# Will this change to a Trainium2 kernel pass its check?

The kernel runs 3 model parts in a row (w2v, aftf, olmo1) on the 8 cores of one Trainium2 chip. It is written with Tile and Bass and kept as a source tree under src/, which a build step joins into one file. The check builds it, runs it in the instruction-level simulator with the race detector on, and compares the outputs with a reference. The source before the change passes.

## The change

~~~diff
--- a/src/w2v/attend.py
+++ b/src/w2v/attend.py
@@ -7,42 +7,43 @@
 from src.w2v.mixing import Mixing
 from src.w2v.qkv import Heads, Projection
 ENTER = [
-    *(("C", 0), ("X", 0), ("N", 0, "p"), ("W", 0), ("C", 1), ("X", 1), ("C", 2), ("N", 1, "d"), ("T", 0), ("B",), ("X", 2), ("W", 1), ("T", 1)),
-    *(("C", 3), ("N", 2, "d"), ("Q", 0, 0, 0), ("W", 2), ("X", 3), ("C", 4), ("Q", 0, 0, 1), ("K", 0, 0, 0), ("K", 0, 0, 1), ("C", 5)),
-    *(("T", 2), ("N", 3, "p"), ("X", 4, 5), ("L", 7), ("A",), ("V", 0, 0, 0), ("V", 0, 0, 1), ("C", 6), ("T", 3), ("N", 4, "p"), ("C", 7), ("N", 5, "p")),
-    *(("X", 6, 7), ("T", 4), ("C", 8), ("T", 5), ("N", 6, "p"), ("C", 9), ("X", 8, 9), ("Q", 0, 1, 0), ("Q", 0, 1, 1), ("K", 0, 1, 0), ("N", 7, "p")),
-    *(("K", 0, 1, 1), ("N", 9, "d"), ("N", 8, "p")),
+    *(("C", 0), ("X", 0), ("N", 0, "p"), ("W", 0), ("C", 1), ("X", 1), ("N", 1, "a"), ("C", 2), ("X", 2), ("T", 0), ("C", 3), ("N", 2, "p"), ("X", 3)),
+    *(("T", 1), ("C", 4), ("B", 0, 2), ("W", 1), ("X", 4), ("Q", 0, 0, 0), ("N", 3, "p"), ("C", 5), ("Q", 0, 0, 1), ("K", 0, 0, 0), ("N", 4, "d")),
+    *(("K", 0, 0, 1), ("C", 6), ("T", 2), ("X", 5, 6), ("T", 3), ("W", 2), ("B", 2, 3), ("C", 7), ("V", 0, 0, 0), ("V", 0, 0, 1), ("T", 4), ("N", 5, "p")),
+    *(("N", 6, "d"), ("C", 8), ("L", 8), ("A",), ("X", 7, 8), ("Q", 0, 1, 0), ("C", 9), ("X", 9), ("Q", 0, 1, 1), ("N", 7, "p"), ("T", 6), ("K", 0, 1, 0)),
+    *(("K", 0, 1, 1), ("N", 9, "d"), ("T", 5), ("N", 8, "p"), ("T", 7)),
 ]
 PROJECT = [
-    *(("T", 6), ("M",), ("M",), ("T", 7), ("M",), ("M",), ("V", 0, 1, 0), ("M",), ("T", 8), ("M",), ("Q", 1, 0, 0), ("M",), ("T", 9), ("L", 6), ("M",)),
-    *(("Q", 1, 0, 1), ("R", 0, 0), ("M",), ("K", 1, 0, 0), ("M",), ("M",), ("K", 1, 0, 1), ("M",), ("E", 0, 0, 0), ("V", 0, 1, 1), ("M",), ("E", 0, 0, 1)),
-    *(("M",), ("Q", 1, 1, 0), ("M",), ("M",), ("Q", 1, 1, 1), ("M",), ("E", 0, 0, 2), ("M",), ("K", 1, 1, 0), ("M",), ("M",), ("K", 1, 1, 1)),
+    *(("M",), ("M",), ("V", 0, 1, 0), ("M",), ("M",), ("T", 8), ("M",), ("Q", 1, 0, 0), ("M",), ("M",), ("Q", 1, 0, 1), ("M",), ("M",), ("K", 1, 0, 0)),
+    *(("R", 0, 0), ("M",), ("M",), ("K", 1, 0, 1), ("E", 0, 0, 0), ("M",), ("M",), ("V", 0, 1, 1), ("M",), ("M",), ("T", 9), ("L", 2), ("E", 0, 0, 1)),
+    *(("M",), ("M",), ("V", 1, 0, 0), ("M",), ("M",), ("E", 0, 0, 2), ("Q", 1, 1, 0), ("M",), ("E", 0, 0, 3), ("Q", 1, 1, 1), ("K", 1, 1, 0), ("R", 0, 1)),
+    *(("E", 0, 0, 4), ("K", 1, 1, 1)),
 ]
 MIX_FIRST = [
-    *(("E", 0, 0, 3), ("R", 0, 1), ("M",), ("M",), ("E", 0, 0, 4), ("V", 1, 0, 0), ("M",), ("M",), ("V", 1, 0, 1), ("E", 0, 1, 0), ("M",), ("M",), ("S", 0, 0)),
-    *(("E", 0, 1, 1), ("M",), ("M",), ("S", 0, 1), ("F", 0, 0), ("M",), ("E", 0, 1, 2), ("M",), ("F", 0, 1), ("M",), ("M",), ("E", 0, 1, 3), ("V", 1, 1, 0)),
-    *(("R", 1, 0), ("M",), ("M",), ("V", 1, 1, 1), ("E", 0, 1, 4), ("M",), ("M",), ("E", 1, 0, 0), ("M",), ("M",), ("S", 0, 2), ("M",), ("M",)),
+    *(("M",), ("M",), ("S", 0, 0), ("E", 0, 1, 0), ("M",), ("M",), ("M",), ("M",), ("V", 1, 0, 1), ("E", 0, 1, 1), ("M",), ("M",), ("M",), ("M",)),
+    *(("V", 1, 1, 0), ("E", 0, 1, 2), ("F", 0, 0), ("S", 0, 1), ("M",), ("M",), ("V", 1, 1, 1), ("E", 0, 1, 3), ("F", 0, 1), ("R", 1, 0), ("M",), ("M",)),
+    *(("M",), ("M",), ("E", 0, 1, 4), ("M",), ("M",), ("S", 0, 2), ("E", 1, 0, 0), ("M",), ("M",)),
 ]
 MIX_SECOND = [
-    *(("R", 1, 1), ("E", 1, 0, 1), ("F", 0, 2), ("S", 0, 3), ("E", 1, 0, 2), ("F", 0, 3), ("S", 0, 4), ("E", 1, 0, 3), ("F", 0, 4), ("E", 1, 0, 4)),
-    *(("E", 1, 1, 0), ("E", 1, 1, 1), ("S", 1, 0), ("E", 1, 1, 2), ("S", 1, 1), ("F", 1, 0), ("E", 1, 1, 3), ("S", 1, 2), ("F", 1, 1), ("E", 1, 1, 4)),
+    *(("R", 1, 1), ("F", 0, 2), ("S", 0, 3), ("E", 1, 0, 1), ("F", 0, 3), ("S", 0, 4), ("E", 1, 0, 2), ("E", 1, 0, 3), ("F", 0, 4), ("E", 1, 0, 4)),
+    *(("E", 1, 1, 0), ("E", 1, 1, 1), ("S", 1, 0), ("E", 1, 1, 2), ("S", 1, 1), ("E", 1, 1, 3), ("F", 1, 0), ("S", 1, 2), ("E", 1, 1, 4), ("F", 1, 1)),
     *(("F", 1, 2), ("S", 1, 3), ("S", 1, 4), ("F", 1, 3), ("F", 1, 4)),
 ]
-def attend(env, more_loads, weights, own):
+def attend(env, more_loads, own):
     tables.switch(env, tables.LOGEXP)
     work, ring = env.arena.space("work"), env.arena.space("ring", skip=env.arena.base_of_slot(8))
     entry = Entry(env, ring)
-    warm(env, 7, 8.0)
-    entry.load(0, 3)
-    env.stream.fill(1)
-    entry.load(3, 6)
+    warm(env, 7, 9.0)
     heads = Heads(env, work)
-    proj = Projection(env, ring, weights.qkv, entry.h, heads)
-    proj.load()
+    proj = Projection(env, ring, entry.h, heads)
+    sems = [env.stream.lend() for _ in range(14)]
+    for kind in "xxxqxxkxvxx":
+        entry.load(sems.pop()) if kind == "x" else proj.load("qkv".index(kind), sems.pop())
+    proj.load_vectors(sems.pop)
     mix = work.tile([P, CORES, OWN], BF16, "mix")
     maxima = Maxima(env, work, heads)
-    mixing = Mixing(env, work, heads, proj.bias[:, 2:3], mix)
-    norms = dict(d=env.nc.vector, p=env.nc.gpsimd)
+    mixing = Mixing(env, work, ring, heads, proj.bias[:, 2:3], mix)
+    norms = dict(d=env.nc.vector, p=env.nc.gpsimd, a=env.nc.scalar)
     steps = {
         "C": entry.statistics,
         "X": entry.columns_of,
@@ -66,7 +67,6 @@
             steps[kind](*at)
     follow(ENTER)
     follow(PROJECT)
-    weights.qkv.done()
     maxima.more_banks()
     follow(MIX_FIRST)
     mixing.more_banks()
--- a/src/w2v/entry.py
+++ b/src/w2v/entry.py
@@ -1,30 +1,35 @@
-from src.common.base import ALU, BF16, D, KT, P
+from src.common.base import ACT, ALU, BF16, D, F32, KT, P
 from src.common.norm import RowStats
 from src.common.stream import fetch
-from src.w2v.config import EPS, TILES, TOKENS
-ALONE = 2
+from src.w2v.config import EPS, TOKENS
+LOADS = ((0, 1), (1, 1), (2, 1), (3, 1), (4, 1), (5, 2), (7, 2), (9, 1))
 class Entry:
     def __init__(self, env, space):
         self.env, self.x, self.loads = env, [], []
-        for first, count in [(t, 1) for t in range(ALONE)] + [(t, 2) for t in range(ALONE, TILES, 2)]:
+        for first, count in LOADS:
             tile = space.tile([P, count, D], BF16, f"x_rows{first}")
             self.x += [tile[:, i, :] for i in range(count)]
             self.loads.append((tile, first, count))
         self.h = space.tile([P, KT, TOKENS], BF16, "h_all")
         self.stats, self.columns = RowStats(env, space, 2, 3), {}
+        self.shift = space.turns(2, [P, 1], F32, "row_shift")
         self.turned = env.arena.banks((0, 1), [P, KT, P], BF16, "turned")
-    def load(self, first, last):
-        x = self.env.ins["w2v_x"][:, :].rearrange("(t p) d -> p t d", p=P)
-        for tile, at, count in self.loads[first:last]:
-            fetch(self.env, self.env.stream.lend(), tile, [(tile[:], x[:, at : at + count, :])])
+    def load(self, sem):
+        x, (tile, at, count) = self.env.ins["w2v_x"][:, :].rearrange("(t p) d -> p t d", p=P), self.loads.pop(0)
+        fetch(self.env, sem, tile, [(tile[:], x[:, at : at + count, :])])
     def statistics(self, t):
         self.stats.take(self.x[t], t)
     def columns_of(self, *tiles):
         self.columns |= self.stats.close(EPS)
         assert all(t in self.columns for t in tiles), tiles
     def norm(self, t, engine):
-        x, (minus, rstd) = self.x[t], self.columns.pop(t)
-        engine.tensor_scalar(x, x, minus, rstd, ALU.add, ALU.mult)
+        x, (minus, rstd), scalar = self.x[t], self.columns.pop(t), self.env.nc.scalar
+        if engine is not scalar:
+            engine.tensor_scalar(x, x, minus, rstd, ALU.add, ALU.mult)
+            return
+        shift = self.shift()
+        scalar.activation(shift[:], minus, ACT.Identity, scale=rstd)
+        scalar.activation(x, x, ACT.Identity, bias=shift[:], scale=rstd)
     def turn(self, t):
         nc, x, ps = self.env.nc, self.x[t], self.turned()
         for k in range(KT):
--- a/src/w2v/loads.py
+++ b/src/w2v/loads.py
@@ -1,10 +1,9 @@
 from src.common.mlp import mlp_loads
-from src.common.stream import row_runs, row_tiles
+from src.common.stream import row_tiles
 def loads(ins):
-    qkv = [row_runs(ins[f"w2v_w_{n}"]) for n in "qkv"]
     w_o = row_tiles(ins["w2v_w_o"])
-    return [qkv, w_o[:, 0:4, :], w_o[:, 4:8, :], *mlp_loads(ins["w2v_w_up"], ins["w2v_w_down"])]
+    return [w_o[:, 0:4, :], w_o[:, 4:8, :], *mlp_loads(ins["w2v_w_up"], ins["w2v_w_down"])]
 class Weights:
     def __init__(self, blocks):
-        self.qkv, self.w_o, self.mlp = blocks[0], blocks[1:3], blocks[3:]
+        self.w_o, self.mlp = blocks[:2], blocks[2:]
 
--- a/src/w2v/maxima.py
+++ b/src/w2v/maxima.py
@@ -12,14 +12,17 @@
         self.ps = self.env.arena.banks((2, 3, 6, 7), [P, HALF], F32, "max_ps")
     def step(self):
         nc, (s, i, c, h) = self.env.nc, self.units.pop(0)
-        ps, row, col, own = self.ps(), s * SEG + i * P, s * SEG + c * HALF, self.heads.own(h)
-        nc.tensor.matmul(ps[:], self.heads.q[own, row : row + P], self.heads.k[own, col : col + HALF], start=True, stop=True)
-        nc.vector.tensor_reduce(self.part[s][:, i, h, c : c + 1], ps[:], axis=AX.X, op=ALU.max)
+        ps, row, col = self.ps(), s * SEG + i * P, s * SEG + c * HALF
+        nc.tensor.matmul(ps[:], self.heads.q[:, h, row : row + P], self.heads.k[:, h, col : col + HALF], start=True, stop=True)
+        nc.vector.tensor_reduce(self.part[s][:, i, 1 - h, c : c + 1], ps[:], axis=AX.X, op=ALU.max)
     def rows(self, s, c):
         nc, (first, last) = self.env.nc, CHUNKS[s][c]
         nc.vector.tensor_reduce(self.minus[:, first:last, ::E], self.part[s][:, first:last], axis=AX.X, op=ALU.max, negate=True)
         ps = self.env.arena.bank(5, [P, last - first, P], BF16, "max_turn")
         for i in range(first, last):
             nc.tensor.transpose(ps[:, i - first, :], self.minus[:, i, :], self.env.consts.identity[:])
-        nc.scalar.copy(self.heads.top[:, s * SEG + first * P : s * SEG + last * P], ps[:].rearrange("p t c -> p (t c)"))
+        flat, cols = ps[:].rearrange("p t c -> p (t c)"), slice(s * SEG + first * P, s * SEG + last * P)
+        for h, copy in enumerate((nc.scalar.copy, nc.vector.tensor_copy)):
+            o = self.heads.other(h)
+            copy(self.heads.q[o, h, cols], flat[o, :])
 
--- a/src/w2v/mixing.py
+++ b/src/w2v/mixing.py
@@ -1,13 +1,13 @@
 from src.common.base import ACT, ALU, BANK, BF16, CORES, F32, P
 from src.w2v.config import CHUNKS, E, HEADS, SCALE, SEG, SEG_TILES, SEGS, TAIL
 class Mixing:
-    def __init__(self, env, space, heads, bias, mix):
+    def __init__(self, env, space, wide_space, heads, bias, mix):
         self.env, self.heads, self.bias, self.mix = env, heads, bias, mix
         (first, second), (third, last) = CHUNKS
         assert first[1] - first[0] == last[1] - last[0]
         width = lambda chunk: [P, SEG_TILES, HEADS, (chunk[1] - chunk[0]) * P]
         turn = space.turns(1, width(first), BF16, "exp_narrow")
-        wide = [space.tile(width(chunk), BF16, f"exp_wide{s}") for s, chunk in enumerate((second, third))]
+        wide = [wide_space.tile(width(chunk), BF16, f"exp_wide{s}") for s, chunk in enumerate((second, third))]
         self.ex = [[turn(), wide[0]], [wide[1], turn()]]
         self.rec = space.turns(2, [P, HEADS], F32, "mix_rec")
         self.rows = space.turns(2, [P, HEADS, E], BF16, "mix_rows")
@@ -20,11 +20,7 @@
         a, b = (s * SEG + t * P for t in CHUNKS[s][c])
         key = s * SEG + j * P
         for h in range(HEADS):
-            own = heads.own(h)
-            nc.tensor.matmul(ps[:, h, : b - a], heads.k[own, key : key + P], heads.q[own, a:b], start=True, stop=False)
-        for h in range(HEADS):
-            row = heads.row(h)
-            nc.tensor.matmul(ps[:, h, : b - a], heads.ones[row, :], heads.top[row, a:b], start=False, stop=True)
+            nc.tensor.matmul(ps[:, h, : b - a], heads.k[:, h, key : key + P], heads.q[:, h, a:b], start=True, stop=True)
         nc.scalar.activation(self.ex[s][c][:, j], ps[:, :, : b - a], ACT.Exp, scale=SCALE)
     def more_banks(self):
         self.ps = self.env.arena.banks((2, 0), [P, HEADS, BANK], F32, "exp_ps")
--- a/src/w2v/plan.py
+++ b/src/w2v/plan.py
@@ -17,7 +17,7 @@
             env.cols.load(env, env.hold, 6, "w2v", VECTORS, env.nc.sync)
             more_loads()
             self.rows = own.load_rows(env, side)
-        attend(env, small_loads, self.weights, land)
+        attend(env, small_loads, land)
         env.cols.turn(env, "w2v")
     def project(self, land):
         env, self.space = self.env, self.env.arena.space("work")
--- a/src/w2v/qkv.py
+++ b/src/w2v/qkv.py
@@ -1,50 +1,60 @@
 from src.common.base import ACT, ALU, BANK, BF16, F32, KT, P
-from src.common.stream import fetch
+from src.common.stream import fetch, row_runs
 from src.w2v.config import CHUNKS, E, HEADS, SEG_TILES, TILES, TOKENS
+HOW = {(0, 0, 0): "act", (0, 0, 1): "pool", (0, 1, 0): "pool", (0, 1, 1): "pool", (1, 0, 0): "act", (1, 0, 1): "dve", (1, 1, 0): "act", (1, 1, 1): "dve"}
 class Heads:
     def __init__(self, env, space):
         nc = env.nc
-        self.q, self.k, self.top = (space.tile([P, TOKENS], BF16, f"{n}_heads") for n in ("q", "k", "top"))
+        self.q = space.tile([P, HEADS, TOKENS], BF16, "q_heads")
+        self.k = space.tile([P, HEADS, TOKENS], BF16, "k_heads")
         self.v = space.tile([P, TILES, HEADS, E + 1], BF16, "v_heads")
-        self.ones = space.tile([P, P], BF16, "ones")
-        nc.vector.memset(self.ones[:], 1.0)
+        for h in range(HEADS):
+            nc.vector.memset(self.q[self.other(h), h, :], 0.0)
+            nc.vector.memset(self.k[self.other(h), h, :], 0.0)
+            nc.gpsimd.memset(self.k[self.extra(h), h, :], 1.0)
         nc.vector.memset(self.v[:, :, :, E : E + 1], 1.0)
     @staticmethod
     def own(h):
         return slice(E * h, E * h + E)
     @staticmethod
-    def row(h):
-        return slice(E * h, E * h + 1)
+    def other(h):
+        return slice(E * (1 - h), E * (1 - h) + E)
+    @staticmethod
+    def extra(h):
+        return slice(E * (1 - h), E * (1 - h) + 1)
 class Projection:
-    def __init__(self, env, space, block, h, heads):
-        self.env, self.h, self.heads, self.block, self.open = env, h, heads, block, {}
-        self.w = [space.tile([P, KT, P], BF16, f"qkv_gained{j}") for j in range(3)]
+    def __init__(self, env, space, h, heads):
+        self.env, self.h, self.heads, self.open = env, h, heads, {}
+        self.raw, self.w = ([space.tile([P, KT, P], BF16, f"qkv_{n}{j}") for j in range(3)] for n in ("raw", "gained"))
         self.bias = env.hold.tile([P, 3], F32, "qkv_bias")
         self.ps = env.arena.banks((2, 3), [P, BANK], F32, "qk_ps")
         self.vps = env.arena.banks((4,), [P, BANK // P, P], F32, "v_ps")
-    def load(self):
+    def load_vectors(self, sems):
         env = self.env
         self.gain, self.shift = (env.hold.tile([P, KT], BF16, f"norm_{n}") for n in "gb")
         self.rows = env.hold.tile([3, P], BF16, "qkv_bias_rows")
         order = "(p k) -> p k"
         for tile, name in ((self.gain, "w2v_g_a"), (self.shift, "w2v_b_a")):
-            fetch(env, env.stream.lend(), tile, [(tile[:], env.ins[name][:].rearrange(order, p=P))], env.nc.scalar)
+            fetch(env, sems(), tile, [(tile[:], env.ins[name][:].rearrange(order, p=P))], env.nc.scalar)
         biases = [(self.rows[j : j + 1, :], env.ins[f"w2v_b_{n}"][:].unsqueeze(0)) for j, n in enumerate("qkv")]
-        fetch(env, env.stream.lend(), self.rows, biases, env.nc.scalar)
+        fetch(env, sems(), self.rows, biases, env.nc.scalar)
+    def load(self, j, sem):
+        fetch(self.env, sem, self.raw[j], [(self.raw[j][:], row_runs(self.env.ins[f"w2v_w_{'qkv'[j]}"]))])
     def gained(self, j):
         g = self.gain[:].unsqueeze(2).broadcast_to([P, KT, P])
-        self.env.nc.gpsimd.tensor_tensor(self.w[j][:], self.block.views[j], g, ALU.mult)
-    def biases(self):
+        self.env.nc.gpsimd.tensor_tensor(self.w[j][:], self.raw[j][:], g, ALU.mult)
+    def biases(self, first, last):
         env, nc, shift = self.env, self.env.nc, self.shift
-        own = env.hold.tile([P, 3], F32, "qkv_own_bias")
-        turned = env.arena.bank(5, [P, 4], BF16, "bias_turn")
-        nc.tensor.transpose(turned[:, 0:3], self.rows[:], env.consts.identity[0:3, 0:3])
-        nc.vector.tensor_copy(own[:], turned[:, 0:3])
+        if first == 0:
+            self.own = env.hold.tile([P, 3], F32, "qkv_own_bias")
+            turned = env.arena.bank(5, [P, 4], BF16, "bias_turn")
+            nc.tensor.transpose(turned[:, 0:3], self.rows[:], env.consts.identity[0:3, 0:3])
+            nc.vector.tensor_copy(self.own[:], turned[:, 0:3])
         ps = env.arena.bank(6, [P, 3], F32, "bias_ps")
-        for j, w in enumerate(self.block.views):
+        for j in range(first, last):
             for k in range(KT):
-                nc.tensor.matmul(ps[:, j : j + 1], w[:, k, :], shift[:, k : k + 1], start=k == 0, stop=k == KT - 1)
-        nc.vector.tensor_tensor(self.bias[:], ps[:], own[:], ALU.add)
+                nc.tensor.matmul(ps[:, j : j + 1], self.raw[j][:, k, :], shift[:, k : k + 1], start=k == 0, stop=k == KT - 1)
+        nc.vector.tensor_tensor(self.bias[:, first:last], ps[:, first:last], self.own[:, first:last], ALU.add)
     def _half(self, key, half, new):
         if half == 0:
             self.open[key] = new()
@@ -57,7 +67,19 @@
         for k in ks:
             nc.tensor.matmul(ps[:, :n], self.w[j][:, k, :], self.h[:, k, at : at + n], start=k == 0, stop=k == KT - 1)
         if half:
-            nc.scalar.activation(dst[:, at : at + n], ps[:, :n], ACT.Identity, bias=self.bias[:, j : j + 1])
+            self._spread(dst, ps, slice(at, at + n), n, self.bias[:, j : j + 1], HOW[j, s, c])
+    def _spread(self, dst, ps, cols, n, bias, how):
+        nc, own = self.env.nc, self.heads.own
+        if how == "pool":
+            nc.scalar.activation(dst[:, 0, cols], ps[:, :n], ACT.Identity, bias=bias)
+            nc.gpsimd.tensor_copy(dst[own(1), 1, cols], dst[own(1), 0, cols])
+            nc.gpsimd.memset(dst[self.heads.extra(0), 0, cols], 0.0)
+            return
+        nc.scalar.activation(dst[own(0), 0, cols], ps[own(0), :n], ACT.Identity, bias=bias[own(0), :])
+        if how == "act":
+            nc.scalar.activation(dst[own(1), 1, cols], ps[own(1), :n], ACT.Identity, bias=bias[own(1), :])
+        else:
+            nc.vector.tensor_scalar(dst[own(1), 1, cols], ps[own(1), :n], bias[own(1), :], None, ALU.add)
     def values(self, s, c, half):
         nc, heads = self.env.nc, self.heads
         first, last = (s * SEG_TILES + t for t in CHUNKS[s][c])
~~~

## Review

The diff shows fourteen semaphores lent in one list in src/w2v/attend.py, the qkv weights taken out of the streamed blocks, and exp_wide tiles moved into the ring space. This look asks where lend, base_of_slot, space, fill, turns and banks are defined and who else calls them across src/.

~~~text
$ grep -rnE 'lend\(|base_of_slot|def (space|fill|turns|banks|bank|fetch|row_runs|row_tiles|tile|done|close|take|hold)\b|\.fill\(|stream\.|arena\.space|Stream\(|Arena\(' src
src/olmo1/plan.py:9:        self.env, self.weights = env, Weights(env.stream.plan(loads(env.ins)))
src/olmo1/plan.py:14:        self.space = self.env.arena.space("work")
src/olmo1/plan.py:22:        self.env.stream.resume(first)
src/schedule.py:17:    env.arena = Arena(stack, tc)
src/schedule.py:18:    env.hold = env.arena.space("hold")
src/schedule.py:22:    env.stream = Stream(env, env.arena.space("ring").turns(SLOTS, [P, SLOT], BF16, "slot"))
src/schedule.py:29:            side = env.arena.space("lands", skip=SIDE)
src/schedule.py:36:            w2v.fill(4)
src/schedule.py:39:            w2v.fill(6)
src/schedule.py:41:            w2v.fill(8)
src/common/norm.py:15:    def take(self, x, name):
src/common/norm.py:23:    def close(self, eps):
src/common/arena.py:21:    def base_of_slot(n):
src/common/arena.py:23:    def space(self, zone, skip=0, size=None):
src/common/arena.py:27:    def bank(self, number, shape, dtype, name):
src/common/arena.py:30:    def banks(self, numbers, shape, dtype, name):
src/common/arena.py:46:    def tile(self, shape, dtype, name):
src/common/arena.py:48:    def turns(self, n, shape, dtype, name):
src/common/stream.py:13:    def done(self):
src/common/stream.py:14:        self.stream.release(self)
src/common/stream.py:15:def fetch(env, sem, tile, transfers, queue=None, behind=None):
src/common/stream.py:25:    def lend(self):
src/common/stream.py:32:    def fill(self, upto):
src/common/stream.py:48:            self.fill(self.freed + SLOTS)
src/common/stream.py:54:        self.fill(self.loaded + count)
src/common/stream.py:57:        self.fill(self.freed + SLOTS)
src/common/stream.py:58:def row_tiles(w):
src/common/stream.py:60:def row_runs(w):
src/common/lands.py:6:        space = env.arena.space("lands")
src/common/lands.py:14:        nc, space = env.nc, env.arena.space("lands")
src/common/lands.py:25:        space = env.arena.space("lands")
src/aftf/mlp.py:9:        work = env.arena.space("work")
src/aftf/plan.py:12:        self.env, self.weights = env, Weights(env.stream.plan(loads(env.ins)))
src/aftf/plan.py:30:        self.env.stream.more(2, f.first)
src/aftf/plan.py:40:        self.env.stream.more(2, self.own.project())
src/aftf/plan.py:49:        env.stream.more(3, m.up())
src/aftf/plan.py:56:        env.stream.more(1, m.add_up(land, self.own.z, y))
src/w2v/plan.py:12:        self.env, self.weights = env, Weights(env.stream.plan(loads(env.ins)))
src/w2v/plan.py:23:        env, self.space = self.env, self.env.arena.space("work")
src/w2v/plan.py:41:        env.stream.pause()
(48 lines in all)
~~~

The result placed fetch, lend, fill, row_tiles and row_runs in src/common/stream.py from line 15 to line 60, and the slots in src/schedule.py line 22. This look asks how lend picks a semaphore, what count a lent semaphore reaches, and what fill and release wait for.

~~~text
$ cat -n src/common/stream.py | sed -n '1,66p'
1	from src.common.arena import SLOTS
2	from src.common.base import P
3	from src.common.order import wait_for
4	SLOT = 4096
5	class Block:
6	    def __init__(self, stream, srcs):
7	        self.stream, self.srcs, self.views, self.slot, self.over = stream, srcs, None, None, False
8	        assert all(s.shape[0] == P for s in srcs) and sum(s.shape[1] * s.shape[2] for s in srcs) <= SLOT
9	    @property
10	    def view(self):
11	        (one,) = self.views
12	        return one
13	    def done(self):
14	        self.stream.release(self)
15	def fetch(env, sem, tile, transfers, queue=None, behind=None):
16	    with env.tc.tile_critical(name="fetch", done={(sem, 16 * len(transfers)): [tile]}):
17	        wait_for(env, env.tc.active_crit_inst, behind)
18	        for dst, src in transfers:
19	            (queue or env.nc.sync).dma_start(dst, src).then_inc(sem, 16)
20	class Stream:
21	    def __init__(self, env, slots):
22	        self.env, self.slots, self.blocks, self.loaded, self.freed = env, slots, [], 0, 0
23	        self.sems = [env.tc.alloc_semaphore(f"slot{i}") for i in range(SLOTS)]
24	        self.gate, self.paused, self.lent = None, True, 0
25	    def lend(self):
26	        self.lent += 1
27	        return self.sems[SLOTS - self.lent]
28	    def plan(self, loads):
29	        new = [Block(self, src if isinstance(src, list) else [src]) for src in loads]
30	        self.blocks += new
31	        return new
32	    def fill(self, upto):
33	        while self.loaded < min(upto, len(self.blocks)):
34	            block = self.blocks[self.loaded]
35	            slot, at, block.views = self.slots(), 0, []
36	            block.slot = slot
37	            for src in block.srcs:
38	                _, k, n = src.shape
39	                block.views.append(slot[:, at : at + k * n].rearrange("p (k n) -> p k n", k=k))
40	                at += k * n
41	            fetch(self.env, self.sems[self.loaded % SLOTS], slot, list(zip(block.views, block.srcs)), behind=self.gate)
42	            self.loaded += 1
43	    def release(self, block):
44	        block.over = True
45	        while self.freed < len(self.blocks) and self.blocks[self.freed].over:
46	            self.freed += 1
47	        if not self.paused:
48	            self.fill(self.freed + SLOTS)
49	    def pause(self):
50	        self.paused = True
51	    def more(self, count, gate):
52	        self.gate = gate
53	        assert self.loaded + count <= self.freed + SLOTS
54	        self.fill(self.loaded + count)
55	    def resume(self, gate):
56	        self.paused, self.gate = False, gate
57	        self.fill(self.freed + SLOTS)
58	def row_tiles(w):
59	    return w[:, :].rearrange("(k p) n -> p k n", p=P)
60	def row_runs(w):
61	    return w[:, :].rearrange("(p k) n -> p k n", p=P)
~~~

The first listing placed base_of_slot, space, bank, banks, tile and turns in src/common/arena.py from line 21 to line 48. This look asks which byte ranges the zones work, ring and hold cover, how a tile is placed, and whether two spaces over one zone share bytes.

~~~text
$ cat -n src/common/arena.py | sed -n '1,66p'
1	from math import prod
2	from concourse import mybir
3	from src.common.base import KIB
4	SLOT_BYTES = 8 * KIB
5	SLOTS = 17
6	ZONES = dict(hold=11 * KIB, lands=24 * KIB + 512, work=36 * KIB, ring=SLOTS * SLOT_BYTES)
7	SIDE = 12 * KIB
8	LIMIT = 207 * KIB + 768
9	ALIGN = 32
10	BANK_BYTES = 2 * KIB
11	class Arena:
12	    def __init__(self, stack, tc):
13	        assert sum(ZONES.values()) <= LIMIT, sum(ZONES.values())
14	        self.sbuf = stack.enter_context(tc.sbuf_pool(name="arena", bufs=1))
15	        self.psum = stack.enter_context(tc.psum_pool(name="banks", bufs=1))
16	        self.base, at = {}, 0
17	        for name, size in ZONES.items():
18	            self.base[name] = at
19	            at += size
20	    @staticmethod
21	    def base_of_slot(n):
22	        return n * SLOT_BYTES
23	    def space(self, zone, skip=0, size=None):
24	        end = self.base[zone] + (ZONES[zone] if size is None else skip + size)
25	        assert end <= self.base[zone] + ZONES[zone]
26	        return Space(self, zone, self.base[zone] + skip, end)
27	    def bank(self, number, shape, dtype, name):
28	        assert number * BANK_BYTES + prod(shape[1:]) * mybir.dt.size(dtype) <= 8 * BANK_BYTES
29	        return self.psum.tile(shape, dtype, name=name, offset=number * BANK_BYTES)
30	    def banks(self, numbers, shape, dtype, name):
31	        return Turns(lambda i: self.bank(numbers[i % len(numbers)], shape, dtype, name))
32	class Turns:
33	    def __init__(self, make):
34	        self.make, self.count = make, 0
35	    def __call__(self):
36	        self.count += 1
37	        return self.make(self.count - 1)
38	class Space:
39	    def __init__(self, arena, zone, at, end):
40	        self.arena, self.zone, self.at, self.end = arena, zone, at, end
41	    def _take(self, shape, dtype):
42	        at, size = self.at, prod(shape[1:]) * mybir.dt.size(dtype)
43	        self.at += -(-size // ALIGN) * ALIGN
44	        assert self.at <= self.end, f"{self.zone}: {self.at - self.end} bytes too many"
45	        return at
46	    def tile(self, shape, dtype, name):
47	        return self.arena.sbuf.tile(shape, dtype, name=name, offset=self._take(shape, dtype))
48	    def turns(self, n, shape, dtype, name):
49	        places = [self._take(shape, dtype) for _ in range(n)]
50	        return Turns(lambda i: self.arena.sbuf.tile(shape, dtype, name=name, offset=places[i % n]))
51	    def sub(self, size):
52	        at = self.at
53	        self.at += -(-size // ALIGN) * ALIGN
54	        assert self.at <= self.end
55	        return Space(self.arena, self.zone, at, self.at)
56	    def over(self):
57	        return Space(self.arena, self.zone, self.at, self.end)
~~~

The stream file shows that lend returns sems[17 - lent] and that fill uses sems[loaded % 17], so fourteen lends reach sems 16 down to 3; the arena file shows 17 slots of 8 KiB. This look asks what the L, A, M, R and other steps of src/w2v/attend.py do and which function calls fill.

~~~text
$ cat -n src/w2v/attend.py | sed -n '1,80p'
1	from src.common import tables
2	from src.common.base import BF16, CORES, P
3	from src.common.warm import warm
4	from src.w2v.config import OWN
5	from src.w2v.entry import Entry
6	from src.w2v.maxima import Maxima
7	from src.w2v.mixing import Mixing
8	from src.w2v.qkv import Heads, Projection
9	ENTER = [
10	    *(("C", 0), ("X", 0), ("N", 0, "p"), ("W", 0), ("C", 1), ("X", 1), ("C", 2), ("N", 1, "d"), ("T", 0), ("B",), ("X", 2), ("W", 1), ("T", 1)),
11	    *(("C", 3), ("N", 2, "d"), ("Q", 0, 0, 0), ("W", 2), ("X", 3), ("C", 4), ("Q", 0, 0, 1), ("K", 0, 0, 0), ("K", 0, 0, 1), ("C", 5)),
12	    *(("T", 2), ("N", 3, "p"), ("X", 4, 5), ("L", 7), ("A",), ("V", 0, 0, 0), ("V", 0, 0, 1), ("C", 6), ("T", 3), ("N", 4, "p"), ("C", 7), ("N", 5, "p")),
13	    *(("X", 6, 7), ("T", 4), ("C", 8), ("T", 5), ("N", 6, "p"), ("C", 9), ("X", 8, 9), ("Q", 0, 1, 0), ("Q", 0, 1, 1), ("K", 0, 1, 0), ("N", 7, "p")),
14	    *(("K", 0, 1, 1), ("N", 9, "d"), ("N", 8, "p")),
15	]
16	PROJECT = [
17	    *(("T", 6), ("M",), ("M",), ("T", 7), ("M",), ("M",), ("V", 0, 1, 0), ("M",), ("T", 8), ("M",), ("Q", 1, 0, 0), ("M",), ("T", 9), ("L", 6), ("M",)),
18	    *(("Q", 1, 0, 1), ("R", 0, 0), ("M",), ("K", 1, 0, 0), ("M",), ("M",), ("K", 1, 0, 1), ("M",), ("E", 0, 0, 0), ("V", 0, 1, 1), ("M",), ("E", 0, 0, 1)),
19	    *(("M",), ("Q", 1, 1, 0), ("M",), ("M",), ("Q", 1, 1, 1), ("M",), ("E", 0, 0, 2), ("M",), ("K", 1, 1, 0), ("M",), ("M",), ("K", 1, 1, 1)),
20	]
21	MIX_FIRST = [
22	    *(("E", 0, 0, 3), ("R", 0, 1), ("M",), ("M",), ("E", 0, 0, 4), ("V", 1, 0, 0), ("M",), ("M",), ("V", 1, 0, 1), ("E", 0, 1, 0), ("M",), ("M",), ("S", 0, 0)),
23	    *(("E", 0, 1, 1), ("M",), ("M",), ("S", 0, 1), ("F", 0, 0), ("M",), ("E", 0, 1, 2), ("M",), ("F", 0, 1), ("M",), ("M",), ("E", 0, 1, 3), ("V", 1, 1, 0)),
24	    *(("R", 1, 0), ("M",), ("M",), ("V", 1, 1, 1), ("E", 0, 1, 4), ("M",), ("M",), ("E", 1, 0, 0), ("M",), ("M",), ("S", 0, 2), ("M",), ("M",)),
25	]
26	MIX_SECOND = [
27	    *(("R", 1, 1), ("E", 1, 0, 1), ("F", 0, 2), ("S", 0, 3), ("E", 1, 0, 2), ("F", 0, 3), ("S", 0, 4), ("E", 1, 0, 3), ("F", 0, 4), ("E", 1, 0, 4)),
28	    *(("E", 1, 1, 0), ("E", 1, 1, 1), ("S", 1, 0), ("E", 1, 1, 2), ("S", 1, 1), ("F", 1, 0), ("E", 1, 1, 3), ("S", 1, 2), ("F", 1, 1), ("E", 1, 1, 4)),
29	    *(("F", 1, 2), ("S", 1, 3), ("S", 1, 4), ("F", 1, 3), ("F", 1, 4)),
30	]
31	def attend(env, more_loads, weights, own):
32	    tables.switch(env, tables.LOGEXP)
33	    work, ring = env.arena.space("work"), env.arena.space("ring", skip=env.arena.base_of_slot(8))
34	    entry = Entry(env, ring)
35	    warm(env, 7, 8.0)
36	    entry.load(0, 3)
37	    env.stream.fill(1)
38	    entry.load(3, 6)
39	    heads = Heads(env, work)
40	    proj = Projection(env, ring, weights.qkv, entry.h, heads)
41	    proj.load()
42	    mix = work.tile([P, CORES, OWN], BF16, "mix")
43	    maxima = Maxima(env, work, heads)
44	    mixing = Mixing(env, work, heads, proj.bias[:, 2:3], mix)
45	    norms = dict(d=env.nc.vector, p=env.nc.gpsimd)
46	    steps = {
47	        "C": entry.statistics,
48	        "X": entry.columns_of,
49	        "N": lambda t, e: entry.norm(t, norms[e]),
50	        "A": more_loads,
51	        "W": proj.gained,
52	        "B": proj.biases,
53	        "L": lambda n: env.stream.more(n, entry.stats.last),
54	        "T": entry.turn,
55	        "Q": lambda *at: proj.queries_or_keys(0, *at),
56	        "K": lambda *at: proj.queries_or_keys(1, *at),
57	        "V": proj.values,
58	        "M": maxima.step,
59	        "R": maxima.rows,
60	        "E": mixing.exponentials,
61	        "S": mixing.sums,
62	        "F": mixing.turn,
63	    }
64	    def follow(names):
65	        for kind, *at in names:
66	            steps[kind](*at)
67	    follow(ENTER)
68	    follow(PROJECT)
69	    weights.qkv.done()
70	    maxima.more_banks()
71	    follow(MIX_FIRST)
72	    mixing.more_banks()
73	    follow(MIX_SECOND)
74	    env.links.scatter([(own[:], mix[:])], "R p S a -> S p R a")
~~~

The arena file shows that Arena.space starts at the base of its zone plus skip and that a space places its tiles in order; with skip=base_of_slot(8) in attend.py, that ring space begins at slot 8. This look asks how src/schedule.py orders the calls w2v.fill(4), w2v.fill(6) and w2v.fill(8), the lands and the three models around the attention.

~~~text
$ cat -n src/schedule.py | sed -n '1,70p'
1	from contextlib import ExitStack
2	from src.aftf.plan import Aftf
3	from src.common.arena import SIDE, SLOTS, Arena
4	from src.common.base import BF16, ENG, P
5	from src.common.columns import Columns
6	from src.common.consts import Consts
7	from src.common.env import Env
8	from src.common.exchange import session
9	from src.common.lands import FirstLands, LastLands, SecondLands
10	from src.common.section import Counter
11	from src.common.stream import SLOT, Stream
12	from src.olmo1 import config as olmo1_config
13	from src.olmo1.plan import Olmo1
14	from src.w2v.plan import W2v
15	def begin(stack, tc, ins, outs):
16	    env = Env(tc, tc.nc, ins, outs)
17	    env.arena = Arena(stack, tc)
18	    env.hold = env.arena.space("hold")
19	    stack.enter_context(tc.manual_schedule(engines={ENG.PE, ENG.SP, ENG.Activation, ENG.DVE}))
20	    env.consts, env.cols = Consts(env), Columns()
21	    env.counters = {engine: Counter(env, engine) for engine in ("pe", "act", "dve")}
22	    env.stream = Stream(env, env.arena.space("ring").turns(SLOTS, [P, SLOT], BF16, "slot"))
23	    return env
24	def run(tc, ins, outs):
25	    with ExitStack() as stack:
26	        env = begin(stack, tc, ins, outs)
27	        w2v, aftf, olmo1 = W2v(env), Aftf(env), Olmo1(env)
28	        with session(env, FirstLands(env), 3) as lands:
29	            side = env.arena.space("lands", skip=SIDE)
30	            w2v.attend(lands.mix, side, lambda: aftf.small_loads(side, olmo1_config.VECTORS))
31	            env.cols.turn(env, "rest")
32	            aftf.near.exponentials()
33	            w2v.project(lands.mix)
34	            w2v.mlp()
35	            aftf.enter(w2v.next_tokens(), w2v.space.over(), lands.h1)
36	            w2v.fill(4)
37	            aftf.near.turn()
38	            aftf.features.biases()
39	            w2v.fill(6)
40	            aftf.mix(lands.mix1)
41	            w2v.fill(8)
42	            aftf.project(lands.mix1)
43	        with session(env, SecondLands(env), 8) as lands:
44	            fold = olmo1.start_fold(aftf.own.space)
45	            aftf.second_norm(lands.h2)
46	            w2v.finish()
47	            y1 = aftf.mlp(lands.share, fold)
48	            olmo1.enter(y1, lands.unit)
49	            w2v.turn_rows(olmo1.space)
50	            first = olmo1.hidden(lands.unit)
51	            y1_sent = olmo1.send_rows(lands, first)
52	            y0_sent = w2v.send_rows(lands.y0, first)
53	            last = olmo1.first_half()
54	            env.links.store(outs[0][:, :], lands.y0, y0_sent)
55	            env.links.store(outs[1][:, :], lands.y1, y1_sent, behind=last)
56	        with session(env, LastLands(env), 4) as lands:
57	            olmo1.second_half(lands)
~~~

The diff drops the qkv entry from the blocks of src/w2v/loads.py and moves exp_wide into the ring space. This look asks how src/w2v/plan.py calls attend, what small_loads does, which blocks follow, and at which point the stream is paused.

~~~text
$ cat -n src/w2v/plan.py | sed -n '1,60p'
1	from src.common.base import BF16, F32, KT, P
2	from src.common.mlp import Pass
3	from src.common.project import Accumulators
4	from src.w2v import output, own
5	from src.w2v.attend import attend
6	from src.w2v.config import FULL, NEXT, OWN, REST, VECTORS
7	from src.w2v.loads import Weights, loads
8	BLOCKS = 8
9	ACC_BANKS = (5, 6, 7)
10	class W2v:
11	    def __init__(self, env):
12	        self.env, self.weights = env, Weights(env.stream.plan(loads(env.ins)))
13	        self.y = env.hold.tile([P, KT, OWN], BF16, "y0")
14	    def attend(self, land, side, more_loads):
15	        env = self.env
16	        def small_loads():
17	            env.cols.load(env, env.hold, 6, "w2v", VECTORS, env.nc.sync)
18	            more_loads()
19	            self.rows = own.load_rows(env, side)
20	        attend(env, small_loads, self.weights, land)
21	        env.cols.turn(env, "w2v")
22	    def project(self, land):
23	        env, self.space = self.env, self.env.arena.space("work")
24	        self.z = self.space.tile([P, KT, OWN], F32, "w2v_z")
25	        self.h = self.space.tile([P, KT, OWN], BF16, "w2v_h2")
26	        self.hids = [self.space.sub(1024) for _ in range(2)]
27	        scratch = self.space.over()
28	        zb = scratch.tile([P, KT, OWN], BF16, "w2v_zb")
29	        res = own.residual(env, scratch, *self.rows)
30	        own.out_project(env, self.weights.w_o, land, res, self.z, zb)
31	        self.hids.insert(0, scratch.sub(1536))
32	        own.norm(env, scratch, self.z, zb, self.h)
33	    def mlp(self):
34	        env, b_up = self.env, (self.env.cols.tiles["w2v"], self.env.cols["w2v_b_up"])
35	        self.acc = Accumulators(env, ACC_BANKS, OWN, "w2v_acc")
36	        def part(js, cols, banks, i, release):
37	            return Pass(env, self.weights.mlp, self.h, b_up, self.acc, banks, self.hids[i], js, cols, release)
38	        part(range(0, FULL), slice(0, OWN), (0, 1, 2), 0, True).run()
39	        own.add_bias(env, self.z)
40	        part(range(FULL, BLOCKS), NEXT, (0, 1, 2), 1, False).run()
41	        env.stream.pause()
42	        self.rest = part(range(FULL, BLOCKS), REST, (0, 1), 2, True)
43	        output.add_up(env, self.acc, self.z, self.y, NEXT)
44	    def next_tokens(self):
45	        return self.y[:, :, NEXT]
46	    def fill(self, count):
47	        self.rest.step(count)
48	    def finish(self):
49	        self.rest.run()
50	        output.add_up(self.env, self.acc, self.z, self.y, REST)
51	    def turn_rows(self, space):
52	        self.rows = output.turn_rows(self.env, space, self.y)
53	    def send_rows(self, land, behind):
54	        return output.send_rows(self.env, self.rows, land, behind)
~~~

The diff gives the exp_wide tiles of src/w2v/mixing.py to the ring space and feeds the score matmul from zero-padded heads. This look asks in which order the exp tiles are written and read, which banks the steps use, and how the values are consumed.

~~~text
$ cat -n src/w2v/mixing.py | sed -n '1,60p'
1	from src.common.base import ACT, ALU, BANK, BF16, CORES, F32, P
2	from src.w2v.config import CHUNKS, E, HEADS, SCALE, SEG, SEG_TILES, SEGS, TAIL
3	class Mixing:
4	    def __init__(self, env, space, heads, bias, mix):
5	        self.env, self.heads, self.bias, self.mix = env, heads, bias, mix
6	        (first, second), (third, last) = CHUNKS
7	        assert first[1] - first[0] == last[1] - last[0]
8	        width = lambda chunk: [P, SEG_TILES, HEADS, (chunk[1] - chunk[0]) * P]
9	        turn = space.turns(1, width(first), BF16, "exp_narrow")
10	        wide = [space.tile(width(chunk), BF16, f"exp_wide{s}") for s, chunk in enumerate((second, third))]
11	        self.ex = [[turn(), wide[0]], [wide[1], turn()]]
12	        self.rec = space.turns(2, [P, HEADS], F32, "mix_rec")
13	        self.rows = space.turns(2, [P, HEADS, E], BF16, "mix_rows")
14	        self.ps = env.arena.banks((0,), [P, HEADS, BANK], F32, "exp_ps")
15	        self.sum = env.arena.banks((4,), [P, HEADS, E + 1], F32, "mix_ps")
16	        self.turn_ps = env.arena.banks((5,), [P, P], BF16, "mix_turn")
17	        self.open = {}
18	    def exponentials(self, s, c, j):
19	        nc, heads, ps = self.env.nc, self.heads, self.ps()
20	        a, b = (s * SEG + t * P for t in CHUNKS[s][c])
21	        key = s * SEG + j * P
22	        for h in range(HEADS):
23	            own = heads.own(h)
24	            nc.tensor.matmul(ps[:, h, : b - a], heads.k[own, key : key + P], heads.q[own, a:b], start=True, stop=False)
25	        for h in range(HEADS):
26	            row = heads.row(h)
27	            nc.tensor.matmul(ps[:, h, : b - a], heads.ones[row, :], heads.top[row, a:b], start=False, stop=True)
28	        nc.scalar.activation(self.ex[s][c][:, j], ps[:, :, : b - a], ACT.Exp, scale=SCALE)
29	    def more_banks(self):
30	        self.ps = self.env.arena.banks((2, 0), [P, HEADS, BANK], F32, "exp_ps")
31	        self.sum = self.env.arena.banks((4, 6), [P, HEADS, E + 1], F32, "mix_ps")
32	        self.turn_ps = self.env.arena.banks((5, 7), [P, P], BF16, "mix_turn")
33	    def sums(self, s, i):
34	        nc = self.env.nc
35	        c = next(c for c, (a, b) in enumerate(CHUNKS[s]) if a <= i < b)
36	        at, ps = (i - CHUNKS[s][c][0]) * P, self.sum()
37	        for h in range(HEADS):
38	            for j in range(SEG_TILES):
39	                v = self.heads.v[:, s * SEG_TILES + j, h, :]
40	                nc.tensor.matmul(ps[:, h, :], self.ex[s][c][:, j, h, at : at + P], v, start=j == 0, stop=j == SEG_TILES - 1)
41	        rec, rows = self.rec(), self.rows()
42	        self.open[s, i] = rows
43	        nc.vector.reciprocal(rec[:], ps[:, :, E])
44	        nc.vector.tensor_tensor(rows[:], ps[:, :, 0:E], rec[:].unsqueeze(2).broadcast_to([P, HEADS, E]), ALU.mult)
45	    def turn(self, s, i):
46	        nc, rows, tp = self.env.nc, self.open.pop((s, i)), self.turn_ps()
47	        nc.tensor.transpose(tp[:], rows[:].rearrange("p h e -> p (h e)"), self.env.consts.identity[:])
48	        t = s * SEG_TILES + i
49	        if t < CORES:
50	            dst = self.mix[:, t, TAIL:].rearrange("p (two t) -> p two t", two=2)
51	            src = tp[:].rearrange("p (t two) -> p two t", two=2)
52	        else:
53	            first = (t - CORES) * (P // TAIL)
54	            dst = self.mix[:, first : first + P // TAIL, 0:TAIL]
55	            src = tp[:].rearrange("p (o t) -> p o t", t=TAIL)
56	        nc.scalar.activation(dst, src, ACT.Identity, bias=self.bias)
~~~

The diff adds the function _spread to src/w2v/qkv.py and splits biases over a range of columns. This look asks how the halves of the projections and of the values read h, the gained weights and the bias, and which destination slices they write.

~~~text
$ cat -n src/w2v/qkv.py | sed -n '1,80p'
1	from src.common.base import ACT, ALU, BANK, BF16, F32, KT, P
2	from src.common.stream import fetch
3	from src.w2v.config import CHUNKS, E, HEADS, SEG_TILES, TILES, TOKENS
4	class Heads:
5	    def __init__(self, env, space):
6	        nc = env.nc
7	        self.q, self.k, self.top = (space.tile([P, TOKENS], BF16, f"{n}_heads") for n in ("q", "k", "top"))
8	        self.v = space.tile([P, TILES, HEADS, E + 1], BF16, "v_heads")
9	        self.ones = space.tile([P, P], BF16, "ones")
10	        nc.vector.memset(self.ones[:], 1.0)
11	        nc.vector.memset(self.v[:, :, :, E : E + 1], 1.0)
12	    @staticmethod
13	    def own(h):
14	        return slice(E * h, E * h + E)
15	    @staticmethod
16	    def row(h):
17	        return slice(E * h, E * h + 1)
18	class Projection:
19	    def __init__(self, env, space, block, h, heads):
20	        self.env, self.h, self.heads, self.block, self.open = env, h, heads, block, {}
21	        self.w = [space.tile([P, KT, P], BF16, f"qkv_gained{j}") for j in range(3)]
22	        self.bias = env.hold.tile([P, 3], F32, "qkv_bias")
23	        self.ps = env.arena.banks((2, 3), [P, BANK], F32, "qk_ps")
24	        self.vps = env.arena.banks((4,), [P, BANK // P, P], F32, "v_ps")
25	    def load(self):
26	        env = self.env
27	        self.gain, self.shift = (env.hold.tile([P, KT], BF16, f"norm_{n}") for n in "gb")
28	        self.rows = env.hold.tile([3, P], BF16, "qkv_bias_rows")
29	        order = "(p k) -> p k"
30	        for tile, name in ((self.gain, "w2v_g_a"), (self.shift, "w2v_b_a")):
31	            fetch(env, env.stream.lend(), tile, [(tile[:], env.ins[name][:].rearrange(order, p=P))], env.nc.scalar)
32	        biases = [(self.rows[j : j + 1, :], env.ins[f"w2v_b_{n}"][:].unsqueeze(0)) for j, n in enumerate("qkv")]
33	        fetch(env, env.stream.lend(), self.rows, biases, env.nc.scalar)
34	    def gained(self, j):
35	        g = self.gain[:].unsqueeze(2).broadcast_to([P, KT, P])
36	        self.env.nc.gpsimd.tensor_tensor(self.w[j][:], self.block.views[j], g, ALU.mult)
37	    def biases(self):
38	        env, nc, shift = self.env, self.env.nc, self.shift
39	        own = env.hold.tile([P, 3], F32, "qkv_own_bias")
40	        turned = env.arena.bank(5, [P, 4], BF16, "bias_turn")
41	        nc.tensor.transpose(turned[:, 0:3], self.rows[:], env.consts.identity[0:3, 0:3])
42	        nc.vector.tensor_copy(own[:], turned[:, 0:3])
43	        ps = env.arena.bank(6, [P, 3], F32, "bias_ps")
44	        for j, w in enumerate(self.block.views):
45	            for k in range(KT):
46	                nc.tensor.matmul(ps[:, j : j + 1], w[:, k, :], shift[:, k : k + 1], start=k == 0, stop=k == KT - 1)
47	        nc.vector.tensor_tensor(self.bias[:], ps[:], own[:], ALU.add)
48	    def _half(self, key, half, new):
49	        if half == 0:
50	            self.open[key] = new()
51	        return self.open[key], range(half * KT // 2, (half + 1) * KT // 2)
52	    def queries_or_keys(self, j, s, c, half):
53	        nc, heads = self.env.nc, self.heads
54	        ps, ks = self._half((j, s, c), half, self.ps)
55	        first, last = (s * SEG_TILES + t for t in CHUNKS[s][c])
56	        at, n, dst = first * P, (last - first) * P, (heads.q, heads.k)[j]
57	        for k in ks:
58	            nc.tensor.matmul(ps[:, :n], self.w[j][:, k, :], self.h[:, k, at : at + n], start=k == 0, stop=k == KT - 1)
59	        if half:
60	            nc.scalar.activation(dst[:, at : at + n], ps[:, :n], ACT.Identity, bias=self.bias[:, j : j + 1])
61	    def values(self, s, c, half):
62	        nc, heads = self.env.nc, self.heads
63	        first, last = (s * SEG_TILES + t for t in CHUNKS[s][c])
64	        if half == 0:
65	            self.open["v", s, c] = self.vps()
66	        ps, middle = self.open["v", s, c], (first + last) // 2
67	        for t in range(*((first, middle) if half == 0 else (middle, last))):
68	            for k in range(KT):
69	                nc.tensor.matmul(ps[:, t - first, :], self.h[:, k, t * P : (t + 1) * P], self.w[2][:, k, :], start=k == 0, stop=k == KT - 1)
70	        if half:
71	            src = ps[:, : last - first, :].rearrange("p t (h e) -> p t h e", h=HEADS)
72	            nc.scalar.copy(heads.v[:, first:last, :, 0:E], src)
~~~

Line 65 of src/w2v/qkv.py keeps the v_ps tile of bank 4 open from V half 0 to half 1, and line 15 of src/w2v/mixing.py puts mix_ps in bank 4; the new lists put S 0 0 between V 1 0 0 and V 1 0 1. Other hazards are the semaphores lent down to sem 3, exp_wide under slots, and the R and M order. What does Tile do when a tile is placed over an open one?

~~~text
$ grep -rnE 'def .*(overlap|releas|alloc_tile|_wait_for|deadlock)|overlapping|[Dd]eadlock|released before|after (it was |being )?release' lib/concourse
(library or docs, not printed)
~~~

The result pointed to lib/concourse/tile_rust.pyi, where generate_releases stands at line 729, and to lib/concourse/tile_scheduler.py, where lines 119 to 146 raise an exception when a scheduling frame has found something parked for good. This look asks whether a tile's slot is released after its last access, so that S 0 0 in bank 4 would wait for V 1 0 1.

~~~text
$ cat -n lib/concourse/tile_rust.pyi | sed -n '705,780p'
(library or docs, not printed)
~~~

Those lines name generate_releases but do not show when a slot is released. The open question stays the v_ps tile of bank 4, allocated by V 1 0 0 and still used by V 1 0 1, with mix_ps of S 0 0 placed between. What do the pages of docs say about tiles placed by offset over one another, and about a wait for a release?

~~~text
$ grep -rnE 'offset=|overlap|[Dd]eadlock|last (access|use|read)|released|still (in use|live|open)' docs
(library or docs, not printed)
~~~

The grep pointed to docs/trainium-docs/programming-models/02-tile.md, lines 48 to 62: tiles placed by offset may overlap, and Tile adds a wait before the first write of the later tile. The matmul on line 40 of src/w2v/mixing.py writes bank 4 for S 0 0. Which accesses must end before that first write, and what follows if one of them is traced later?

~~~text
$ cat -n docs/trainium-docs/programming-models/02-tile.md | sed -n '44,103p'
(library or docs, not printed)
~~~

Lines 48 to 62 answer: for tiles placed with offset=, Tile holds back the first write to a tile as long as any tile written before it on the same bytes is still to be used. With PE in the manual schedule of src/schedule.py line 19, S 0 0 would wait for V 1 0 1 behind it. The semaphore reuse, the ring contents and the block count stay open. Does the check report that circle?

## Verdict

1. The change moves V 1 0 0 into PROJECT, but leaves V 1 0 1 in MIX_FIRST after S 0 0. It likewise puts S 0 1 between V 1 1 0 and V 1 1 1.
2. Before, attend.py lines 22 to 24 closed each V pair before the next S.
3. qkv.py lines 24 and 64 to 72 keep one v_ps tile in bank 4 from half 0 until the scalar copy after half 1. mixing.py lines 15 and 36 to 40 put mix_ps in bank 4 too; its second bank comes with more_banks, called after MIX_FIRST (attend.py line 72).
4. Tile makes the first write of mix_ps wait for the last use of v_ps. That copy needs the V 1 0 1 matmuls, which stand behind the S 0 0 matmuls on PE, whose order is manual (schedule.py line 19). S 0 0 waits for V 1 0 1, and V 1 0 1 for S 0 0: this fires, likely at build.
5. Other hazards: R 0 0 and R 0 1 follow 9 and 20 M steps, against 8 and 20 before; maxima.py was not read, so that order is open. Semaphores 3 to 7, lent by stream.py line 27, are used again by L 8; the gate was not read, so this is open and weighs less. exp_wide under ring slots and the smaller number of blocks loaded are also open.
6. The circle on bank 4 weighs most.

Forecast: deadlock.

## The check

~~~text
tile_stack_w2v_aftf_olmo1.py: 44 modules, 1519 lines
E   concourse.bass_interp.DeadlockException: Deadlock detected!
E   Tile slot_1274 (needed by I-5709, InstRemoteWaitInc from src/common/stream.py:16) is waiting for a slot of tag 'offset=155136 bytes=8192 bufs=1 align_bytes=32' of pool 'arena' (bufs=1); live tiles on the bytes of that tag's free slots: h_all_129.
E   Tile mix_ps_820 (needed by I-821, InstMatmult from src/w2v/mixing.py:36) is waiting for a slot of tag 'offset=8192 bytes=2048 bufs=1 align_bytes=32' of pool 'banks' (bufs=1); all of that tag's slots are held by v_ps_754.
E   If the tiles on a line above must be live at the same time, raise bufs= for their tag or give some of them another tag.
E   If tiles on the same bytes must be live at the same time, give one of them other bytes, for example with offset= or a larger ring window.
Core 0 deadlocked waiting for tile slot slot_1274 (space=SB, bytes=1048576, tag=Some("offset=155136 bytes=8192 bufs=1 align_bytes=32_arena_95")) in I-5709
Core 0 deadlocked waiting for tile slot mix_ps_820 (space=PSUM, bytes=262144, tag=Some("offset=8192 bytes=2048 bufs=1 align_bytes=32_banks_98")) in I-821
(cores stuck: [0]; every core's waits and its program are in check.log)
1 failed
~~~

## Finding the cause

The check answered that the circle on bank 4 is real: mix_ps_820 from src/w2v/mixing.py line 36 waits for v_ps_754, and slot_1274 waits for h_all_129. This look asks for the exact lines of the changed lists in src/w2v/attend.py, and where each V and S step stands.

~~~text
$ cat -n src/w2v/attend.py | sed -n '9,76p'
9	ENTER = [
10	    *(("C", 0), ("X", 0), ("N", 0, "p"), ("W", 0), ("C", 1), ("X", 1), ("N", 1, "a"), ("C", 2), ("X", 2), ("T", 0), ("C", 3), ("N", 2, "p"), ("X", 3)),
11	    *(("T", 1), ("C", 4), ("B", 0, 2), ("W", 1), ("X", 4), ("Q", 0, 0, 0), ("N", 3, "p"), ("C", 5), ("Q", 0, 0, 1), ("K", 0, 0, 0), ("N", 4, "d")),
12	    *(("K", 0, 0, 1), ("C", 6), ("T", 2), ("X", 5, 6), ("T", 3), ("W", 2), ("B", 2, 3), ("C", 7), ("V", 0, 0, 0), ("V", 0, 0, 1), ("T", 4), ("N", 5, "p")),
13	    *(("N", 6, "d"), ("C", 8), ("L", 8), ("A",), ("X", 7, 8), ("Q", 0, 1, 0), ("C", 9), ("X", 9), ("Q", 0, 1, 1), ("N", 7, "p"), ("T", 6), ("K", 0, 1, 0)),
14	    *(("K", 0, 1, 1), ("N", 9, "d"), ("T", 5), ("N", 8, "p"), ("T", 7)),
15	]
16	PROJECT = [
17	    *(("M",), ("M",), ("V", 0, 1, 0), ("M",), ("M",), ("T", 8), ("M",), ("Q", 1, 0, 0), ("M",), ("M",), ("Q", 1, 0, 1), ("M",), ("M",), ("K", 1, 0, 0)),
18	    *(("R", 0, 0), ("M",), ("M",), ("K", 1, 0, 1), ("E", 0, 0, 0), ("M",), ("M",), ("V", 0, 1, 1), ("M",), ("M",), ("T", 9), ("L", 2), ("E", 0, 0, 1)),
19	    *(("M",), ("M",), ("V", 1, 0, 0), ("M",), ("M",), ("E", 0, 0, 2), ("Q", 1, 1, 0), ("M",), ("E", 0, 0, 3), ("Q", 1, 1, 1), ("K", 1, 1, 0), ("R", 0, 1)),
20	    *(("E", 0, 0, 4), ("K", 1, 1, 1)),
21	]
22	MIX_FIRST = [
23	    *(("M",), ("M",), ("S", 0, 0), ("E", 0, 1, 0), ("M",), ("M",), ("M",), ("M",), ("V", 1, 0, 1), ("E", 0, 1, 1), ("M",), ("M",), ("M",), ("M",)),
24	    *(("V", 1, 1, 0), ("E", 0, 1, 2), ("F", 0, 0), ("S", 0, 1), ("M",), ("M",), ("V", 1, 1, 1), ("E", 0, 1, 3), ("F", 0, 1), ("R", 1, 0), ("M",), ("M",)),
25	    *(("M",), ("M",), ("E", 0, 1, 4), ("M",), ("M",), ("S", 0, 2), ("E", 1, 0, 0), ("M",), ("M",)),
26	]
27	MIX_SECOND = [
28	    *(("R", 1, 1), ("F", 0, 2), ("S", 0, 3), ("E", 1, 0, 1), ("F", 0, 3), ("S", 0, 4), ("E", 1, 0, 2), ("E", 1, 0, 3), ("F", 0, 4), ("E", 1, 0, 4)),
29	    *(("E", 1, 1, 0), ("E", 1, 1, 1), ("S", 1, 0), ("E", 1, 1, 2), ("S", 1, 1), ("E", 1, 1, 3), ("F", 1, 0), ("S", 1, 2), ("E", 1, 1, 4), ("F", 1, 1)),
30	    *(("F", 1, 2), ("S", 1, 3), ("S", 1, 4), ("F", 1, 3), ("F", 1, 4)),
31	]
32	def attend(env, more_loads, own):
33	    tables.switch(env, tables.LOGEXP)
34	    work, ring = env.arena.space("work"), env.arena.space("ring", skip=env.arena.base_of_slot(8))
35	    entry = Entry(env, ring)
36	    warm(env, 7, 9.0)
37	    heads = Heads(env, work)
38	    proj = Projection(env, ring, entry.h, heads)
39	    sems = [env.stream.lend() for _ in range(14)]
40	    for kind in "xxxqxxkxvxx":
41	        entry.load(sems.pop()) if kind == "x" else proj.load("qkv".index(kind), sems.pop())
42	    proj.load_vectors(sems.pop)
43	    mix = work.tile([P, CORES, OWN], BF16, "mix")
44	    maxima = Maxima(env, work, heads)
45	    mixing = Mixing(env, work, ring, heads, proj.bias[:, 2:3], mix)
46	    norms = dict(d=env.nc.vector, p=env.nc.gpsimd, a=env.nc.scalar)
47	    steps = {
48	        "C": entry.statistics,
49	        "X": entry.columns_of,
50	        "N": lambda t, e: entry.norm(t, norms[e]),
51	        "A": more_loads,
52	        "W": proj.gained,
53	        "B": proj.biases,
54	        "L": lambda n: env.stream.more(n, entry.stats.last),
55	        "T": entry.turn,
56	        "Q": lambda *at: proj.queries_or_keys(0, *at),
57	        "K": lambda *at: proj.queries_or_keys(1, *at),
58	        "V": proj.values,
59	        "M": maxima.step,
60	        "R": maxima.rows,
61	        "E": mixing.exponentials,
62	        "S": mixing.sums,
63	        "F": mixing.turn,
64	    }
65	    def follow(names):
66	        for kind, *at in names:
67	            steps[kind](*at)
68	    follow(ENTER)
69	    follow(PROJECT)
70	    maxima.more_banks()
71	    follow(MIX_FIRST)
72	    mixing.more_banks()
73	    follow(MIX_SECOND)
74	    env.links.scatter([(own[:], mix[:])], "R p S a -> S p R a")
~~~

The message also names slot_1274, which waits on the bytes of h_all_129, in a wait from src/common/stream.py line 16. This look asks where the stream is advanced, which banks are named across src/w2v, and what CHUNKS holds, since slot 1274 may follow from the stop on PE or be its own circle.

~~~text
$ grep -rnE 'stream\.|\.banks?\(|CHUNKS =|^(SEG|SEGS|TILES|TOKENS|HALF|HEADS|E|OWN|BLOCKS|SEG_TILES)\b' src/w2v
src/w2v/mixing.py:14:        self.ps = env.arena.banks((0,), [P, HEADS, BANK], F32, "exp_ps")
src/w2v/mixing.py:15:        self.sum = env.arena.banks((4,), [P, HEADS, E + 1], F32, "mix_ps")
src/w2v/mixing.py:16:        self.turn_ps = env.arena.banks((5,), [P, P], BF16, "mix_turn")
src/w2v/mixing.py:26:        self.ps = self.env.arena.banks((2, 0), [P, HEADS, BANK], F32, "exp_ps")
src/w2v/mixing.py:27:        self.sum = self.env.arena.banks((4, 6), [P, HEADS, E + 1], F32, "mix_ps")
src/w2v/mixing.py:28:        self.turn_ps = self.env.arena.banks((5, 7), [P, P], BF16, "mix_turn")
src/w2v/config.py:2:TOKENS = 1280
src/w2v/config.py:3:TILES = TOKENS // P
src/w2v/config.py:4:SEG = 640
src/w2v/config.py:5:SEGS = TOKENS // SEG
src/w2v/config.py:6:SEG_TILES = SEG // P
src/w2v/config.py:7:E = 64
src/w2v/config.py:8:HEADS = 2
src/w2v/config.py:11:CHUNKS = (((0, 2), (2, 5)), ((0, 3), (3, 5)))
src/w2v/config.py:12:HALF = SEG // 2
src/w2v/config.py:14:OWN = TAIL + EVEN + ODD
src/w2v/maxima.py:8:        self.ps = env.arena.banks((6, 7), [P, HALF], F32, "max_ps")
src/w2v/maxima.py:12:        self.ps = self.env.arena.banks((2, 3, 6, 7), [P, HALF], F32, "max_ps")
src/w2v/maxima.py:21:        ps = self.env.arena.bank(5, [P, last - first, P], BF16, "max_turn")
src/w2v/plan.py:8:BLOCKS = 8
src/w2v/plan.py:12:        self.env, self.weights = env, Weights(env.stream.plan(loads(env.ins)))
src/w2v/plan.py:41:        env.stream.pause()
src/w2v/own.py:33:    env.stream.resume(first)
src/w2v/attend.py:39:    sems = [env.stream.lend() for _ in range(14)]
src/w2v/attend.py:54:        "L": lambda n: env.stream.more(n, entry.stats.last),
src/w2v/qkv.py:30:        self.ps = env.arena.banks((2, 3), [P, BANK], F32, "qk_ps")
src/w2v/qkv.py:31:        self.vps = env.arena.banks((4,), [P, BANK // P, P], F32, "v_ps")
src/w2v/qkv.py:50:            turned = env.arena.bank(5, [P, 4], BF16, "bias_turn")
src/w2v/qkv.py:53:        ps = env.arena.bank(6, [P, 3], F32, "bias_ps")
src/w2v/entry.py:16:        self.turned = env.arena.banks((0, 1), [P, KT, P], BF16, "turned")
~~~

The printed message shows two waits for tile slots, and check.log holds the whole output. This look asks what check.log says of the instructions that are parked.

~~~text
$ grep -rnE 'v_ps_754|h_all_129|mix_ps_820|slot_1274' check.log
17817:Core 0 deadlocked waiting for tile slot slot_1274 (space=SB, bytes=1048576, tag=Some("offset=155136 bytes=8192 bufs=1 align_bytes=32_arena_95")) in instruction I-5709
17818:Core 0 deadlocked waiting for tile slot mix_ps_820 (space=PSUM, bytes=262144, tag=Some("offset=8192 bytes=2048 bufs=1 align_bytes=32_banks_98")) in instruction I-821
19871:I-1277:  SP DMACopy out=[sym_ap(slot_1274)] in=[sym_ap(w2v_w_up)] queue=qSPDynamicHW mode=Copy oob_is_err=True cce_op=AluOpType.bypass single_packet=False ant_dge_precooked=True  update:S[slot10]+=16 layer=timed_kernel
20212:I-1704:  PE Matmult no_sync_deps=[I-1703] out=[sym_ap(mlp96_8_up2_1557)] in=[sym_ap(w2v_h2_1177), sym_ap(slot_1274)] start_tensor_calc=True stop_tensor_calc=False tile_size=(128, 128) tile_position=(0, 0)  layer=timed_kernel
20213:I-1705:  PE Matmult no_sync_deps=[I-1704] out=[sym_ap(mlp96_8_up2_1557)] in=[sym_ap(w2v_h2_1177), sym_ap(slot_1274)] start_tensor_calc=False stop_tensor_calc=False tile_size=(128, 128) tile_position=(0, 0)  layer=timed_kernel
20214:I-1706:  PE Matmult no_sync_deps=[I-1705] out=[sym_ap(mlp96_8_up2_1557)] in=[sym_ap(w2v_h2_1177), sym_ap(slot_1274)] start_tensor_calc=False stop_tensor_calc=False tile_size=(128, 128) tile_position=(0, 0)  layer=timed_kernel
20215:I-1707:  PE Matmult no_sync_deps=[I-1706] out=[sym_ap(mlp96_8_up2_1557)] in=[sym_ap(w2v_h2_1177), sym_ap(slot_1274)] start_tensor_calc=False stop_tensor_calc=False tile_size=(128, 128) tile_position=(0, 0)  layer=timed_kernel
20216:I-1708:  PE Matmult no_sync_deps=[I-1707] out=[sym_ap(mlp96_8_up2_1557)] in=[sym_ap(w2v_h2_1177), sym_ap(slot_1274)] start_tensor_calc=False stop_tensor_calc=False tile_size=(128, 128) tile_position=(0, 0)  layer=timed_kernel
20217:I-1709:  PE Matmult no_sync_deps=[I-1708] out=[sym_ap(mlp96_8_up2_1557)] in=[sym_ap(w2v_h2_1177), sym_ap(slot_1274)] start_tensor_calc=False stop_tensor_calc=False tile_size=(128, 128) tile_position=(0, 0)  layer=timed_kernel
20218:I-1710:  PE Matmult no_sync_deps=[I-1709] out=[sym_ap(mlp96_8_up2_1557)] in=[sym_ap(w2v_h2_1177), sym_ap(slot_1274)] start_tensor_calc=False stop_tensor_calc=False tile_size=(128, 128) tile_position=(0, 0)  layer=timed_kernel
20219:I-1711:  PE Matmult no_sync_deps=[I-1710] out=[sym_ap(mlp96_8_up2_1557)] in=[sym_ap(w2v_h2_1177), sym_ap(slot_1274)] start_tensor_calc=False stop_tensor_calc=True tile_size=(128, 128) tile_position=(0, 0)  update:S[pe_count]++1 layer=timed_kernel
20232:I-1724:  PE Matmult no_sync_deps=[I-1723] out=[sym_ap(mlp96_8_up0_1555)] in=[sym_ap(w2v_h2_1177), sym_ap(slot_1274)] start_tensor_calc=True stop_tensor_calc=False tile_size=(128, 128) tile_position=(0, 0)  layer=timed_kernel
20233:I-1725:  PE Matmult no_sync_deps=[I-1724] out=[sym_ap(mlp96_8_up0_1555)] in=[sym_ap(w2v_h2_1177), sym_ap(slot_1274)] start_tensor_calc=False stop_tensor_calc=False tile_size=(128, 128) tile_position=(0, 0)  layer=timed_kernel
[cut]
~~~

The list above gave the banks of src/w2v/maxima.py in lines 8 and 12, but left the order of the M units open. This look asks in which order the units run, and which M steps each R step needs, since the cure will move steps of the same list.

~~~text
$ cat -n src/w2v/maxima.py | sed -n '1,30p'
1	from src.common.base import ALU, AX, BF16, F32, P
2	from src.w2v.config import CHUNKS, E, HALF, HEADS, SEG, SEG_TILES, SEGS
3	class Maxima:
4	    def __init__(self, env, space, heads):
5	        self.env, self.heads = env, heads
6	        self.part = [space.tile([P, SEG_TILES, HEADS, 2], F32, f"max_part{s}") for s in range(SEGS)]
7	        self.minus = space.tile([P, SEG_TILES, P], BF16, "max_minus")
8	        self.ps = env.arena.banks((6, 7), [P, HALF], F32, "max_ps")
9	        env.nc.gpsimd.memset(self.minus[:], 0.0)
10	        self.units = [(s, i, c, h) for s in range(SEGS) for i in range(SEG_TILES) for c in range(2) for h in range(HEADS)]
11	    def more_banks(self):
12	        self.ps = self.env.arena.banks((2, 3, 6, 7), [P, HALF], F32, "max_ps")
13	    def step(self):
14	        nc, (s, i, c, h) = self.env.nc, self.units.pop(0)
15	        ps, row, col = self.ps(), s * SEG + i * P, s * SEG + c * HALF
16	        nc.tensor.matmul(ps[:], self.heads.q[:, h, row : row + P], self.heads.k[:, h, col : col + HALF], start=True, stop=True)
17	        nc.vector.tensor_reduce(self.part[s][:, i, 1 - h, c : c + 1], ps[:], axis=AX.X, op=ALU.max)
18	    def rows(self, s, c):
19	        nc, (first, last) = self.env.nc, CHUNKS[s][c]
20	        nc.vector.tensor_reduce(self.minus[:, first:last, ::E], self.part[s][:, first:last], axis=AX.X, op=ALU.max, negate=True)
21	        ps = self.env.arena.bank(5, [P, last - first, P], BF16, "max_turn")
22	        for i in range(first, last):
23	            nc.tensor.transpose(ps[:, i - first, :], self.minus[:, i, :], self.env.consts.identity[:])
24	        flat, cols = ps[:].rearrange("p t c -> p (t c)"), slice(s * SEG + first * P, s * SEG + last * P)
25	        for h, copy in enumerate((nc.scalar.copy, nc.vector.tensor_copy)):
26	            o = self.heads.other(h)
27	            copy(self.heads.q[o, h, cols], flat[o, :])
~~~

maxima.py lines 8 to 12 use banks 6 and 7, then 2, 3, 6 and 7, so no M step touches bank 4; line 19 of attend.py holds V 1 0 0, and lines 23 and 24 hold the rest of both broken pairs. The message has I-821 wait for v_ps and I-5709 for the bytes of h_all, which V 1 1 1 still reads. Does exchanging the V and S steps remove both waits?

The message names mix_ps_820, needed by the matmul of mixing.py line 36, waiting for bank 4, which v_ps_754 holds. The new list opens v_ps with V 1 0 0 at attend.py line 19, runs S 0 0 on line 23 and reaches V 1 0 1 later on that line. Line 24 does the same with V 1 1 0, S 0 1 and V 1 1 1. qkv.py line 31 and mixing.py line 15 both place these tiles in bank 4, and a second bank for sums comes only after MIX_FIRST. PE keeps the listed order, so S 0 0 waits for the copy of V 1 0 1, which stands behind it. The wait of slot_1274 for h_all likely follows, since the V steps read h_all.

~~~diff
--- a/src/w2v/attend.py
+++ b/src/w2v/attend.py
@@ -20,8 +20,8 @@
     *(("E", 0, 0, 4), ("K", 1, 1, 1)),
 ]
 MIX_FIRST = [
-    *(("M",), ("M",), ("S", 0, 0), ("E", 0, 1, 0), ("M",), ("M",), ("M",), ("M",), ("V", 1, 0, 1), ("E", 0, 1, 1), ("M",), ("M",), ("M",), ("M",)),
-    *(("V", 1, 1, 0), ("E", 0, 1, 2), ("F", 0, 0), ("S", 0, 1), ("M",), ("M",), ("V", 1, 1, 1), ("E", 0, 1, 3), ("F", 0, 1), ("R", 1, 0), ("M",), ("M",)),
+    *(("M",), ("M",), ("V", 1, 0, 1), ("E", 0, 1, 0), ("M",), ("M",), ("M",), ("M",), ("S", 0, 0), ("E", 0, 1, 1), ("M",), ("M",), ("M",), ("M",)),
+    *(("V", 1, 1, 0), ("E", 0, 1, 2), ("F", 0, 0), ("V", 1, 1, 1), ("M",), ("M",), ("S", 0, 1), ("E", 0, 1, 3), ("F", 0, 1), ("R", 1, 0), ("M",), ("M",)),
     *(("M",), ("M",), ("E", 0, 1, 4), ("M",), ("M",), ("S", 0, 2), ("E", 1, 0, 0), ("M",), ("M",)),
 ]
 MIX_SECOND = [
~~~

The build likely schedules to the end, since each v_ps tile is now copied out before the next mix_ps tile is placed in bank 4, and h_all gets its last use. The run then likely passes; the reuse of the lent semaphores 3 to 7 by L 8 remains the open risk.

~~~text
tile_stack_w2v_aftf_olmo1.py: 44 modules, 1519 lines
Relative error of output 0 in the simulator: 3.455e-03
Relative error of output 1 in the simulator: 4.429e-03
Relative error of output 2 in the simulator: 5.473e-03
1 passed
~~~

## Why

In the changed lists of src/w2v/attend.py, S 0 0 stands between V 1 0 0 and V 1 0 1, and S 0 1 between V 1 1 0 and V 1 1 1. v_ps (src/w2v/qkv.py) and mix_ps (src/w2v/mixing.py) share PSUM bank 4. The first mix_ps matmul waited for v_ps, whose remaining matmuls stood behind it on PE, manually scheduled. The build's deadlock bears this out: mix_ps_820 waited for a slot held by v_ps_754. One patch exchanged V 1 0 1 with S 0 0 and V 1 1 1 with S 0 1, and the check passed; the second pair and the slot_1274 wait on h_all_129 are not isolated. In these runs, an S step between two V halves on its bank failed; V halves with no S step between them held.

Read before the verdict: src/common/stream.py:1-66, src/common/arena.py:1-66, src/w2v/attend.py:1-80, src/schedule.py:1-70, src/w2v/plan.py:1-60, src/w2v/mixing.py:1-60, src/w2v/qkv.py:1-80, lib/concourse/tile_rust.pyi:705-780, docs/trainium-docs/programming-models/02-tile.md:44-103.
